# Will this change to a Trainium2 kernel pass its check?

The kernel runs 3 model parts in a row (pe, gru, lumina) on the 8 cores of one Trainium2 chip. It is written with Tile and Bass and kept as a source tree under src/, which a build step joins into one file. The check builds it, runs it in the instruction-level simulator with the race detector on, and compares the outputs with a reference. The source before the change passes.

## The change

~~~diff
--- a/src/pe/attention.py
+++ b/src/pe/attention.py
@@ -21,7 +21,7 @@
     if n == 0:
         s.ht.wait(nc.tensor, 10)
     if n == 1:
-        s.t1.wait(nc.tensor, max(count(turns, "dve", "kq", m) for m in (1, 2)))
+        s.t1.wait(nc.tensor, max(count(turns, "dve", "kq", m) for m in (2, 4)))
     q = slice(BLOCKS[b], BLOCKS[b] + Q)
     for kt in range(2):
         j = 2 * (n % PER) + kt
@@ -40,7 +40,7 @@
     if n % PER == 0:
         s.nd.wait(nc.tensor, 2 * b - 2)
     if n in (0, PER):
-        s.nk.wait(nc.tensor, count(turns, "dve", "XY", 4 if n == 0 else 1))
+        s.nk.wait(nc.tensor, count(turns, "dve", "XY", 6 if n == 0 else 3))
     s.vv.wait(nc.tensor, min(n + 1, 5))
     for kt in range(2):
         j = 2 * (n % PER) + kt
--- a/src/pe/config.py
+++ b/src/pe/config.py
@@ -6,5 +6,5 @@
 FIRST = 512
 G, E = 96, 64
 STEPS, SEQ = 6, 16
-GROUPS = {"K": ((0, 256), (256, 512), (768, 512)), "Q": ((0, 512), (512, 256), (768, 512))}
+GROUPS = {"K": ((0, 256), (256, 512), (768, 256), (1024, 256)), "Q": ((0, 256), (256, 512), (768, 512))}
 
--- a/src/pe/front.py
+++ b/src/pe/front.py
@@ -7,19 +7,20 @@
 def names(op, *numbers):
     return " ".join(f"{op}{n}" for n in numbers)
 LAST = attention.PER * len(attention.BLOCKS)
-PE = """H6 M H14 T0 H7 T1 H6 T2 B K0 T3 T4 x0 V0 Q0 T5 c0 c1 T6 c2 c3 K1 T7 T8 c4 c5 y0 T9 x1 k0 q0 V1 K2 k1 V2 x2 k2
-        s0 V3 s1 s2 w0 V4 s3 w1 Q1 s4 w2 s5 w3 y1 s6 w4 Q2a q1 s7 w5 Q2b s8 w6 s9 w7 y2 s10 w8 s11 w9 q2
-        """ + " ".join(f"s{n + 2} w{n}" for n in range(10, LAST - 2)) + f" w{LAST - 2} w{LAST - 1}"
-ACT = "T0 T1 W T2 B K0 T3 T4 V0 Q0 T5 c0 c1 T6 c2 c3 K1 T7 T8 c4 c5 T9 V1 K2 V2 e0 V3 e1 e2 V4 e3 Q1 e4 e5 e6 e7 Q2 " + names("e", *range(8, LAST))
-DVE = """S0 G0 N0 S1 G1 S2 N1 G2 A W N2 S3 G3 S4 N3 G4 S5 N4 G5 x0 S6 N5 G6 X0 S7 N6 G7 S8 N7 G8 S9 N8 G9 y0 N9
-         x1 Y0 X1 k0 q0 x2 X2 Z0 k1 k2 y1 Y1 Z1 q1 d0 y2 Y2 Z2 q2 d1 d2 d3 d4"""
-POOL = "R0 R1 R2 R3 R4 D0 R5 D1 R6 D2 R7 D3 R8 R9 D4 D5"
+PE = """H14 T0 H3 c0 c1 H3 T1 H3 c2 H3 T2 B K0 T3 Q0 c3 c4 c5 T4 x0 V0 T5 V1 T6 K1 T7 T8 y0 K2 T9 x1 k0 q0
+        x2 K3 V2a x3 V2b k1 k2 k3 s0 Q1a V3a s1 s2 w0 Q1b s3 w1 V3b y1 q1 s4 w2 V4 w3 s5 w4 s6 w5 Q2a s7 s8 w6 Q2b
+        s9 w7 s10 w8 y2 s11 w9 s12 w10 q2 s13 w11
+        """ + " ".join(f"s{n + 2} w{n}" for n in range(12, LAST - 2)) + f" w{LAST - 2} w{LAST - 1}"
+ACT = "T0 c0 c1 T1 c2 W T2 B K0 T3 Q0 c3 c4 c5 T4 V0 T5 V1 T6 K1 T7 T8 K2 T9 K3 V2 e0 e1 e2 Q1 e3 V3 e4 V4 e5 e6 e7 Q2 " + names("e", *range(8, LAST))
+DVE = """S0 G0 N0 S1 G1 S2 N1 G2 A W N2 S3 G3 S4 N3 G4 x0 S5 N4 G5 X0 S6 N5 G6 S7 N6 G7 S8 N7 G8 S9 N8 G9 y0 N9
+         x1 Y0 x2 X1 k0 x3 X2 q0 X3 Z0 k1 k2 k3 y1 q1 Y1 Z1 f0 d0 f1 y2 f2 Y2 Z2 q2 f3 d1 f4 f5 d2 f6 f7 d3 d4"""
+POOL = "R0 D0 D1 R1 D2 R2 D3 D4 R3 D5 R4 R5 R6 R7 R8 R9"
 TURNS = Turns(pe=PE, act=ACT, dve=DVE)
 UNIT = {"K": 0, "Q": 1, "k": 0, "q": 1, "x": 0, "y": 1, "X": 0, "Y": 1}
 def section(tc, a, t, k, ins, stream):
     nc, tk = tc.nc, {}
     s = Sems(tc, "pf", own="ws fg fin", pe="bm tr ct pj rt nr pv st2 po fl qt", act="be ht cs qb vv ex ln qs",
-             dve="vec st ag hr t1 qc ro sq nk kb bd cl fm rc nd", pool="ve rs wo cd bz")
+             dve="vec st ag hr t1 qc ro sq nk kb bd cl fm rc nd wo", pool="ve rs cd bz")
     def pe(order):
         for op, i, part in steps(order):
             m = 2 * i + UNIT.get(op, 0)
@@ -36,7 +37,7 @@
             elif op == "c":
                 qkv.table_block(nc, a, t, k, s, i)
             elif op == "V":
-                qkv.values(nc, a, t, s, TURNS, i)
+                qkv.values(nc, a, t, s, i, part)
             elif op in "KQ":
                 qkv.project(nc, a, t, s, TURNS, m, part)
             elif op in "sw":
@@ -80,6 +81,8 @@
                 qkv.bound(nc, t, s, TURNS, i)
             elif op == "d":
                 attention.divide(nc, a, t, k, s, i)
+            elif op == "f":
+                proj.fold_scale(nc, t, s, stream, tk, i)
             else:
                 qkv.combine(nc, a, t, s, TURNS, m)
     def pool(order):
@@ -94,22 +97,24 @@
     with tc.tile_critical(name="pe_front", done=done):
         tk.update(l_load.cond(nc, t, ins, stream))
         tk.update(load.first(nc, t, ins, stream))
+        load.tables(nc, t, ins, stream, tk, nc.gpsimd, 0)
+        pe("H6 M")
+        mod.silu(nc, a, t, s)
+        nc.scalar.preload_act_table_set("natural_log_exp_and_others")
+        load.tables(nc, t, ins, stream, tk, nc.scalar, 1)
         tk.update(load.second(nc, t, s, ins, stream, tk))
         tk.update(l_load.modulation(nc, t, ins, stream))
         tk.update(load.rows(nc, t, ins, stream))
         s.bz.up(nc.gpsimd.memset(t["bvrow"][:, :], 0.0))
         pool(POOL)
         pe(PE)
-        mod.silu(nc, a, t, s)
-        nc.scalar.preload_act_table_set("natural_log_exp_and_others")
         act(ACT)
         dve(DVE)
         attention.report(nc, a, t, s)
         s.vv.wait(nc.sync, 5)
-        s.ro.wait(nc.sync, 6)
+        s.ro.wait(nc.sync, 7)
         tk["w_mod"].append(l_load.w_mod(nc, t, ins, stream, 2))
         tk["w_down"] = load.down(nc, t, ins, stream, 1)
-        proj.fold_scale(nc, t, s, stream, tk, qkv.count(TURNS, "dve", "kq", 4))
         close(nc, a, s, done, "dve act pe pool", [(s.fg, ["flag", "send"])])
     return tk
 
--- a/src/pe/ln_a.py
+++ b/src/pe/ln_a.py
@@ -13,17 +13,17 @@
     b_a, one = t["gb_a"][:, 1, :], t["ones"][0:1, 0:1]
     for m in range(2):
         for ch in range(c.K):
-            pe.matmul(a.bank(5, 1, at=m), lhsT=t["wraw"][:, m, ch, :], rhs=b_a[:, ch : ch + 1], start=ch == 0, stop=False)
-        pe.matmul(a.bank(5, 1, at=m), lhsT=t["braw"][:, m, :], rhs=one, start=False, stop=True)
-    row = a.bank(5, 128, rows=slice(0, 1), at=64)
+            pe.matmul(a.bank(6, 1, at=m), lhsT=t["wraw"][:, m, ch, :], rhs=b_a[:, ch : ch + 1], start=ch == 0, stop=False)
+        pe.matmul(a.bank(6, 1, at=m), lhsT=t["braw"][:, m, :], rhs=one, start=False, stop=True)
+    row = a.bank(6, 128, rows=slice(0, 1), at=64)
     for ch in range(c.K):
         pe.matmul(row, lhsT=b_a[:, ch : ch + 1], rhs=t["wraw"][:, 2, ch, :], start=ch == 0, stop=False)
     s.bm.up(pe.matmul(row, lhsT=one, rhs=t["braw"][:, 2, :], start=False, stop=True))
 def store_biases(nc, a, t, s):
     s.bm.wait(nc.scalar, 1)
     s.bz.wait(nc.scalar, 1)
-    nc.scalar.copy(t["beff"][:, 0:2], a.bank(5, 2))
-    s.be.up(nc.scalar.copy(t["bvrow"][0:1, :], a.bank(5, 128, rows=slice(0, 1), at=64)))
+    nc.scalar.copy(t["beff"][:, 0:2], a.bank(6, 2))
+    s.be.up(nc.scalar.copy(t["bvrow"][0:1, :], a.bank(6, 128, rows=slice(0, 1), at=64)))
 def scale_weights(nc, t, s, stream, tk, eng, chunks):
     s.vec.wait(eng, 1)
     for ticket in tk["w"]:
--- a/src/pe/load.py
+++ b/src/pe/load.py
@@ -13,8 +13,6 @@
         if i in weights:
             m, name = weights[i]
             k["w"].append(stream.load(sp, t["wraw"][:, m, :, :], ins[name].rearrange("(p j) n -> p j n", j=8)))
-        if i in (4, 5):
-            k["cs"] += rope.load(stream, sp, ins[("pe_cos", "pe_sin")[i - 4]], t["csrow"], i - 4, ((0, 4), (512, 4), (1024, 2)))
     k["gb"] = [stream.load(act, t["gb_a"][:, j, :], ins[name].rearrange("(p j) -> p j", j=8)) for j, name in enumerate(("pe_g_a", "pe_b_a"))]
     k["b"] = [stream.load(act, t["braw"][:, j, :], ins[name][:].partition_broadcast(1)) for j, name in enumerate(("pe_b_q", "pe_b_k", "pe_b_v"))]
     return k
@@ -24,6 +22,8 @@
         nc.sync.dma_start(out=t["xo_g"][16 * s : 16 * s + 16, :], in_=g[s, bass.ds(pid * 16, 16), :])
     for n in range(2):
         nc.sync.dma_start(out=t["xo_e"][64 * n : 64 * n + 64, :], in_=ins["pe_x"][bass.ds(pid * 64, 64), 512 * n : 512 * n + 512])
+def tables(nc, t, ins, stream, tk, queue, j):
+    tk["cs"] += rope.load(stream, queue, ins[("pe_cos", "pe_sin")[j]], t["csrow"], j, ((0, 4), (512, 4), (1024, 2)))
 def second(nc, t, s, ins, stream, tk):
     k = {}
     for ticket in tk["w"] + tk["cs"] + tk["gb"] + tk["b"]:
--- a/src/pe/proj.py
+++ b/src/pe/proj.py
@@ -7,12 +7,10 @@
     return t["bc_" + own][0 : OWN[own], i + 1 if own == "g" else i, :]
 def place(a, own, n=0):
     return a.bank(n, rows=slice(0, 96)) if own == "g" else a.bank(2)
-def fold_scale(nc, t, s, stream, tk, ready):
-    s.ro.wait(nc.gpsimd, ready)
-    stream.need(nc.gpsimd, tk["ls_a"])
-    for ch in range(c.K):
-        stream.need(nc.gpsimd, tk["w_o"][ch // 4])
-        s.wo.up(nc.gpsimd.tensor_tensor(out=t["w_o"][:, ch, :], in0=t["w_o"][:, ch, :], in1=t["bc_g"][:, 0, :], op=ALU.mult))
+def fold_scale(nc, t, s, stream, tk, ch):
+    stream.need(nc.vector, tk["ls_a"])
+    stream.need(nc.vector, tk["w_o"][ch // 4])
+    s.wo.up(nc.vector.tensor_tensor(out=t["w_o"][:, ch, :], in0=t["w_o"][:, ch, :], in1=t["bc_g"][:, 0, :], op=ALU.mult))
 def prepare(nc, t, s, stream, tk):
     for ticket in (tk["b_o"], tk["ls_a"]):
         stream.need(nc.vector, ticket)
--- a/src/pe/qkv.py
+++ b/src/pe/qkv.py
@@ -5,8 +5,11 @@
 ALU = mybir.AluOpType
 AX = mybir.AxisListType
 OPS = ("KQ", "kq", "xy", "XY")
-BANK = (2, 3, 2, 6, 2, 7)
-TURN_BANK = (4, 5, 4, 6, 7, 7)
+BANK = (2, 3, 2, 3, 7, 6, 2)
+TURN_BANK = (4, 5, 4, 7, 5, 6, 7)
+BEFORE = {2: ("XY", 0), 3: ("XY", 1), 6: ("XY", 2)}
+TURN_BEFORE = {2: ("kq", 0), 4: ("kq", 1), 6: ("XY", 4), 3: ("kq", 6), 5: ("XY", 5)}
+V_BANK = 6
 def unit(m):
     name = "Q" if m % 2 else "K"
     return (0 if m % 2 else 1), *c.GROUPS[name][m // 2], name
@@ -35,13 +38,16 @@
     s.ct.wait(nc.scalar, x + 1)
     out = t[("cosT", "sinT")[j]][:, at : at + 128 * w].rearrange("q (p n) -> q p n", n=w)
     s.cs.up(nc.scalar.copy(out, a.bank_bf(4 + x % 2, 128 * w).rearrange("q (n p) -> q p n", n=w)))
+def freed(nc, s, turns, by):
+    if by:
+        ops, m = by
+        (s.nk if ops == "XY" else s.t1).wait(nc.tensor, count(turns, "dve", ops, m))
 def project(nc, a, t, s, turns, m, part=""):
     col, at, n, _ = unit(m)
     s.ws.wait(nc.tensor, 8)
     s.ht.wait(nc.tensor, (at + n) // 128)
-    if m in (2, 4):
-        s.nk.wait(nc.tensor, count(turns, "dve", "XY", m - 2))
-    s.vv.wait(nc.tensor, {3: 5, 5: 4}.get(m, 0))
+    freed(nc, s, turns, BEFORE.get(m))
+    s.vv.wait(nc.tensor, 5 if m == 5 else 0)
     for ch in range(4 if part == "b" else 0, 4 if part == "a" else c.K):
         last = nc.tensor.matmul(a.bank(BANK[m], n), lhsT=t["wqkv"][:, col, ch, :], rhs=t["hT"][:, ch, at : at + n], start=ch == 0, stop=ch == c.K - 1, skip_group_check=True)
     if part != "a":
@@ -55,12 +61,7 @@
     col, at, n, _ = unit(m)
     s.qb.wait(nc.tensor, count(turns, "act", "KQ", m))
     s.cs.wait(nc.tensor, 6)
-    if m == 2:
-        s.t1.wait(nc.tensor, count(turns, "dve", "kq", 0))
-    elif m == 4:
-        s.vv.wait(nc.tensor, 2)
-    elif m in (3, 5):
-        s.nk.wait(nc.tensor, count(turns, "dve", "XY", m))
+    freed(nc, s, turns, TURN_BEFORE.get(m))
     s.rt.up(nc.tensor.matmul(a.bank(TURN_BANK[m], n), lhsT=k.rot, rhs=t["qk0"][:, col, at : at + n], start=True, stop=True, skip_group_check=True))
 def combine(nc, a, t, s, turns, m):
     col, at, n, name = unit(m)
@@ -74,7 +75,7 @@
     s.qc.wait(nc.vector, turn)
     s.ro.up(nc.vector.tensor_tensor(out=t[name][:, cols], in0=q, in1=tmp, op=ALU.add))
 MARGIN = 1 + 1 / 64
-K_ALL, Q_UNITS, OTHER, BIAS, LARGER = 3, 4, 8, 11, 14
+K_ALL, Q_UNITS, OTHER, BIAS, LARGER = 4, 5, 8, 11, 14
 def square(nc, t, s, turns, m):
     col, at, n, _ = unit(m)
     q = t["qk0"][:, col, at : at + n]
@@ -97,28 +98,27 @@
     first = K_ALL if u == 0 else Q_UNITS + u
     n = Q_UNITS + u + 1 - first
     if u == 0:
-        s.nk.wait(v, max(count(turns, "dve", "XY", m) for m in (0, 2, 4)))
-        step(v.tensor_reduce(out=x[:, K_ALL : K_ALL + 1], in_=x[:, 0:3], axis=AX.X, op=ALU.max))
+        s.nk.wait(v, max(count(turns, "dve", "XY", m) for m in (0, 2, 4, 6)))
+        step(v.tensor_reduce(out=x[:, K_ALL : K_ALL + 1], in_=x[:, 0:K_ALL], axis=AX.X, op=ALU.max))
     for h in range(2):
         last = v.tensor_copy(x[64 * h : 64 * h + 64, OTHER : OTHER + n], x[64 - 64 * h : 128 - 64 * h, first : first + n])
     step(last)
     step(v.tensor_tensor(out=x[:, LARGER + 2 - n : LARGER + 2], in0=x[:, first : first + n], in1=x[:, OTHER : OTHER + n], op=ALU.max))
     s.bd.up(v.tensor_scalar(x[:, BIAS + u : BIAS + u + 1], x[:, LARGER + 1 : LARGER + 2], x[:, LARGER : LARGER + 1], -c.SCALE * c.HEAD / 2 * MARGIN, ALU.add, ALU.mult))
-def values(nc, a, t, s, turns, v):
-    if v == 3:
-        s.t1.wait(nc.tensor, count(turns, "dve", "kq", 4))
+def values(nc, a, t, s, v, part=""):
     s.ws.wait(nc.tensor, 8)
     s.ht.wait(nc.tensor, 2 * v + 2)
     s.be.wait(nc.tensor, 1)
-    s.vv.wait(nc.tensor, v - 1)
-    for i in range(2):
-        ps = a.bank(6 + v % 2, 128, at=128 * i)
+    s.vv.wait(nc.tensor, v)
+    for i in {"": (0, 1), "a": (0,), "b": (1,)}[part]:
+        ps = a.bank(V_BANK, 128, at=128 * i)
         for ch in range(c.K):
             nc.tensor.matmul(ps, lhsT=t["hT"][:, ch, 128 * (2 * v + i) : 128 * (2 * v + i) + 128], rhs=t["wqkv"][:, 2, ch, :], start=ch == 0, stop=False)
         last = nc.tensor.matmul(ps, lhsT=t["ones"][:, :], rhs=t["bvrow"][:, :], start=False, stop=True)
-    s.pv.up(last)
+    if part != "a":
+        s.pv.up(last)
 def store_values(nc, a, t, s, v):
     s.pv.wait(nc.scalar, v + 1)
     out = t["V"][:, 2 * v : 2 * v + 2, :].rearrange("p n (x d) -> p n x d", x=3)[:, :, 0::2, :]
-    s.vv.up(nc.scalar.copy(out, a.bank(6 + v % 2, 256).rearrange("p (n x d) -> p n x d", n=2, x=2)))
+    s.vv.up(nc.scalar.copy(out, a.bank(V_BANK, 256).rearrange("p (n x d) -> p n x d", n=2, x=2)))
 
~~~

## Review

The change rewrites the engine orders, the unit groups, the PSUM banks and the loads of the pe front section. How does src/pe/front.py turn the orders into instructions, and which semaphores does it use?

~~~text
$ cat -n src/pe/front.py | sed -n '1,80p'
1	from src.common.sems import Sems, close
2	from src.common.turns import Turns, steps
3	from src.common.warm import warm
4	from src.lumina import load as l_load
5	from src.lumina import mod
6	from src.pe import attention, attention_true_max, ln_a, load, proj, qkv
7	def names(op, *numbers):
8	    return " ".join(f"{op}{n}" for n in numbers)
9	LAST = attention.PER * len(attention.BLOCKS)
10	PE = """H6 M H14 T0 H7 T1 H6 T2 B K0 T3 T4 x0 V0 Q0 T5 c0 c1 T6 c2 c3 K1 T7 T8 c4 c5 y0 T9 x1 k0 q0 V1 K2 k1 V2 x2 k2
11	        s0 V3 s1 s2 w0 V4 s3 w1 Q1 s4 w2 s5 w3 y1 s6 w4 Q2a q1 s7 w5 Q2b s8 w6 s9 w7 y2 s10 w8 s11 w9 q2
12	        """ + " ".join(f"s{n + 2} w{n}" for n in range(10, LAST - 2)) + f" w{LAST - 2} w{LAST - 1}"
13	ACT = "T0 T1 W T2 B K0 T3 T4 V0 Q0 T5 c0 c1 T6 c2 c3 K1 T7 T8 c4 c5 T9 V1 K2 V2 e0 V3 e1 e2 V4 e3 Q1 e4 e5 e6 e7 Q2 " + names("e", *range(8, LAST))
14	DVE = """S0 G0 N0 S1 G1 S2 N1 G2 A W N2 S3 G3 S4 N3 G4 S5 N4 G5 x0 S6 N5 G6 X0 S7 N6 G7 S8 N7 G8 S9 N8 G9 y0 N9
15	         x1 Y0 X1 k0 q0 x2 X2 Z0 k1 k2 y1 Y1 Z1 q1 d0 y2 Y2 Z2 q2 d1 d2 d3 d4"""
16	POOL = "R0 R1 R2 R3 R4 D0 R5 D1 R6 D2 R7 D3 R8 R9 D4 D5"
17	TURNS = Turns(pe=PE, act=ACT, dve=DVE)
18	UNIT = {"K": 0, "Q": 1, "k": 0, "q": 1, "x": 0, "y": 1, "X": 0, "Y": 1}
19	def section(tc, a, t, k, ins, stream):
20	    nc, tk = tc.nc, {}
21	    s = Sems(tc, "pf", own="ws fg fin", pe="bm tr ct pj rt nr pv st2 po fl qt", act="be ht cs qb vv ex ln qs",
22	             dve="vec st ag hr t1 qc ro sq nk kb bd cl fm rc nd", pool="ve rs wo cd bz")
23	    def pe(order):
24	        for op, i, part in steps(order):
25	            m = 2 * i + UNIT.get(op, 0)
26	            if op == "M":
27	                mod.turn_cond(nc, a, t, k, s, stream, tk)
28	            elif op == "T":
29	                ln_a.transpose(nc, a, t, k, s, i)
30	            elif op == "B":
31	                ln_a.biases(nc, a, t, s, stream, tk)
32	            elif op == "H":
33	                warm(nc, a, t, i, 7)
34	            elif op in "xy":
35	                qkv.norms(nc, a, t, k, s, TURNS, m)
36	            elif op == "c":
37	                qkv.table_block(nc, a, t, k, s, i)
38	            elif op == "V":
39	                qkv.values(nc, a, t, s, TURNS, i)
40	            elif op in "KQ":
41	                qkv.project(nc, a, t, s, TURNS, m, part)
42	            elif op in "sw":
43	                (attention.scores if op == "s" else attention.weigh)(nc, a, t, s, TURNS, i)
44	            else:
45	                qkv.rotate(nc, a, t, k, s, TURNS, m)
46	    def act(order):
47	        for op, i, _ in steps(order):
48	            if op == "W":
49	                ln_a.scale_weights(nc, t, s, stream, tk, nc.scalar, range(4))
50	            elif op == "T":
51	                ln_a.evacuate(nc, a, t, s, i)
52	            elif op == "B":
53	                ln_a.store_biases(nc, a, t, s)
54	            elif op == "c":
55	                qkv.store_block(nc, a, t, s, i)
56	            elif op == "V":
57	                qkv.store_values(nc, a, t, s, i)
58	            elif op == "e":
59	                attention.exponentials(nc, a, t, s, i)
60	            else:
61	                qkv.add_bias(nc, a, t, s, TURNS, 2 * i + UNIT[op])
62	    def dve(order):
63	        for op, i, _ in steps(order):
64	            m = 2 * i + UNIT.get(op, 0)
65	            if op == "S":
66	                ln_a.stats(nc, t, s, stream, tk, i)
67	            elif op == "G":
68	                ln_a.aggregate(nc, t, s, i)
69	            elif op == "N":
70	                ln_a.normalize(nc, t, s, i)
71	            elif op == "A":
72	                ln_a.gain(nc, t, s, stream, tk)
73	            elif op == "W":
74	                ln_a.scale_weights(nc, t, s, stream, tk, nc.vector, range(4, 8))
75	            elif op in "xy":
76	                qkv.square(nc, t, s, TURNS, m)
77	            elif op in "XY":
78	                qkv.maximum(nc, a, t, s, TURNS, m)
79	            elif op == "Z":
80	                qkv.bound(nc, t, s, TURNS, i)
~~~

The lines showed that one function per engine steps through an order string and that wo belongs to the pool group before the change. In which order does the rest of src/pe/front.py issue the loads and waits?

~~~text
$ cat -n src/pe/front.py | sed -n '80,125p'
80	                qkv.bound(nc, t, s, TURNS, i)
81	            elif op == "d":
82	                attention.divide(nc, a, t, k, s, i)
83	            else:
84	                qkv.combine(nc, a, t, s, TURNS, m)
85	    def pool(order):
86	        for op, i, _ in steps(order):
87	            if op == "R":
88	                ln_a.rstd(nc, t, k, s, i)
89	            else:
90	                qkv.duplicate(nc, t, s, stream, tk, i)
91	    done = {}
92	    a.used.clear()
93	    attention_true_max.expect_to_skip(tc)
94	    with tc.tile_critical(name="pe_front", done=done):
95	        tk.update(l_load.cond(nc, t, ins, stream))
96	        tk.update(load.first(nc, t, ins, stream))
97	        tk.update(load.second(nc, t, s, ins, stream, tk))
98	        tk.update(l_load.modulation(nc, t, ins, stream))
99	        tk.update(load.rows(nc, t, ins, stream))
100	        s.bz.up(nc.gpsimd.memset(t["bvrow"][:, :], 0.0))
101	        pool(POOL)
102	        pe(PE)
103	        mod.silu(nc, a, t, s)
104	        nc.scalar.preload_act_table_set("natural_log_exp_and_others")
105	        act(ACT)
106	        dve(DVE)
107	        attention.report(nc, a, t, s)
108	        s.vv.wait(nc.sync, 5)
109	        s.ro.wait(nc.sync, 6)
110	        tk["w_mod"].append(l_load.w_mod(nc, t, ins, stream, 2))
111	        tk["w_down"] = load.down(nc, t, ins, stream, 1)
112	        proj.fold_scale(nc, t, s, stream, tk, qkv.count(TURNS, "dve", "kq", 4))
113	        close(nc, a, s, done, "dve act pe pool", [(s.fg, ["flag", "send"])])
114	    return tk
~~~

The previous lines showed the dispatch of steps to qkv, ln_a and attention. Which banks, semaphores and counts does each projection and rotation step in src/pe/qkv.py use?

~~~text
$ cat -n src/pe/qkv.py | sed -n '1,80p'
1	from concourse import mybir
2	from src.common import rope
3	from src.pe import config as c
4	AF = mybir.ActivationFunctionType
5	ALU = mybir.AluOpType
6	AX = mybir.AxisListType
7	OPS = ("KQ", "kq", "xy", "XY")
8	BANK = (2, 3, 2, 6, 2, 7)
9	TURN_BANK = (4, 5, 4, 6, 7, 7)
10	def unit(m):
11	    name = "Q" if m % 2 else "K"
12	    return (0 if m % 2 else 1), *c.GROUPS[name][m // 2], name
13	def group(name, row):
14	    return 2 * max(g for g, (at, _) in enumerate(c.GROUPS[name]) if at <= row) + (name == "Q")
15	def count(turns, engine, ops, m):
16	    return turns(engine, ops, ops[m % 2], m // 2)
17	def duplicate(nc, t, s, stream, tk, x):
18	    stream.need(nc.gpsimd, tk["cs"][x])
19	    j, _, w, tile = block(x)
20	    for h in range(2):
21	        last = rope.duplicate(nc, t["csrow"], t["csdup"], slice(tile, tile + w), j, h)
22	    s.cd.up(last)
23	def block(x):
24	    return x // 3, *((0, 4, 0), (512, 4, 4), (1024, 2, 8))[x % 3]
25	def table_block(nc, a, t, k, s, x):
26	    j, at, w, tile = block(x)
27	    s.cd.wait(nc.tensor, x + 1)
28	    s.cs.wait(nc.tensor, x - 1)
29	    s.be.wait(nc.tensor, 1)
30	    for n in range(w):
31	        last = nc.tensor.transpose(a.bank_bf(4 + x % 2, 128, at=128 * n), t["csdup"][:, j, tile + n, :], k.ident)
32	    s.ct.up(last)
33	def store_block(nc, a, t, s, x):
34	    j, at, w, _ = block(x)
35	    s.ct.wait(nc.scalar, x + 1)
36	    out = t[("cosT", "sinT")[j]][:, at : at + 128 * w].rearrange("q (p n) -> q p n", n=w)
37	    s.cs.up(nc.scalar.copy(out, a.bank_bf(4 + x % 2, 128 * w).rearrange("q (n p) -> q p n", n=w)))
38	def project(nc, a, t, s, turns, m, part=""):
39	    col, at, n, _ = unit(m)
40	    s.ws.wait(nc.tensor, 8)
41	    s.ht.wait(nc.tensor, (at + n) // 128)
42	    if m in (2, 4):
43	        s.nk.wait(nc.tensor, count(turns, "dve", "XY", m - 2))
44	    s.vv.wait(nc.tensor, {3: 5, 5: 4}.get(m, 0))
45	    for ch in range(4 if part == "b" else 0, 4 if part == "a" else c.K):
46	        last = nc.tensor.matmul(a.bank(BANK[m], n), lhsT=t["wqkv"][:, col, ch, :], rhs=t["hT"][:, ch, at : at + n], start=ch == 0, stop=ch == c.K - 1, skip_group_check=True)
47	    if part != "a":
48	        s.pj.up(last)
49	def add_bias(nc, a, t, s, turns, m):
50	    col, at, n, _ = unit(m)
51	    s.be.wait(nc.scalar, 1)
52	    s.pj.wait(nc.scalar, count(turns, "pe", "KQ", m))
53	    s.qb.up(nc.scalar.activation(t["qk0"][:, col, at : at + n], a.bank(BANK[m], n), AF.Identity, bias=t["beff"][:, col : col + 1]))
54	def rotate(nc, a, t, k, s, turns, m):
55	    col, at, n, _ = unit(m)
56	    s.qb.wait(nc.tensor, count(turns, "act", "KQ", m))
57	    s.cs.wait(nc.tensor, 6)
58	    if m == 2:
59	        s.t1.wait(nc.tensor, count(turns, "dve", "kq", 0))
60	    elif m == 4:
61	        s.vv.wait(nc.tensor, 2)
62	    elif m in (3, 5):
63	        s.nk.wait(nc.tensor, count(turns, "dve", "XY", m))
64	    s.rt.up(nc.tensor.matmul(a.bank(TURN_BANK[m], n), lhsT=k.rot, rhs=t["qk0"][:, col, at : at + n], start=True, stop=True, skip_group_check=True))
65	def combine(nc, a, t, s, turns, m):
66	    col, at, n, name = unit(m)
67	    cols, turn = slice(at, at + n), count(turns, "dve", "kq", m)
68	    q, tmp = t["qk0"][:, col, cols], t["rope_tmp"][:, turn % 2, 0:n]
69	    s.cs.wait(nc.vector, 6)
70	    s.ro.wait(nc.vector, turn - 2)
71	    s.rt.wait(nc.vector, count(turns, "pe", "kq", m))
72	    s.t1.up(nc.vector.tensor_tensor(out=tmp, in0=a.bank(TURN_BANK[m], n), in1=t["sinT"][:, cols], op=ALU.mult))
73	    s.qc.up(nc.vector.tensor_tensor(out=q, in0=q, in1=t["cosT"][:, cols], op=ALU.mult))
74	    s.qc.wait(nc.vector, turn)
75	    s.ro.up(nc.vector.tensor_tensor(out=t[name][:, cols], in0=q, in1=tmp, op=ALU.add))
76	MARGIN = 1 + 1 / 64
77	K_ALL, Q_UNITS, OTHER, BIAS, LARGER = 3, 4, 8, 11, 14
78	def square(nc, t, s, turns, m):
79	    col, at, n, _ = unit(m)
80	    q = t["qk0"][:, col, at : at + n]
~~~

Line 29 of src/pe/qkv.py makes table_block wait on the tensor engine for be to reach 1, and the diff leaves that line, while the new PE string puts c0 ahead of B. Hazards: this wait, shared PSUM banks, counts of nk, t1 and ro, the scalar queue, the w_o scaling. Which lines of src/ raise or wait for be?

~~~text
$ grep -rnE '\bbe\b' src
src/pe/front.py:21:    s = Sems(tc, "pf", own="ws fg fin", pe="bm tr ct pj rt nr pv st2 po fl qt", act="be ht cs qb vv ex ln qs",
src/pe/ln_a.py:26:    s.be.up(nc.scalar.copy(t["bvrow"][0:1, :], a.bank(5, 128, rows=slice(0, 1), at=64)))
src/pe/qkv.py:29:    s.be.wait(nc.tensor, 1)
src/pe/qkv.py:51:    s.be.wait(nc.scalar, 1)
src/pe/qkv.py:112:    s.be.wait(nc.tensor, 1)
~~~

What do store_biases and biases in src/pe/ln_a.py wait for, and which banks do the transposes use?

~~~text
$ cat -n src/pe/ln_a.py | sed -n '1,75p'
1	from concourse import mybir
2	from src.common import norm
3	from src.pe import config as c
4	AF = mybir.ActivationFunctionType
5	ALU = mybir.AluOpType
6	def gain(nc, t, s, stream, tk):
7	    stream.need(nc.vector, tk["gb"][0])
8	    s.vec.up(nc.vector.tensor_copy(t["gain"][:, :], t["gb_a"][:, 0, :]))
9	def biases(nc, a, t, s, stream, tk):
10	    pe = nc.tensor
11	    for ticket in [tk["gb"][1]] + tk["w"] + tk["b"]:
12	        stream.need(pe, ticket)
13	    b_a, one = t["gb_a"][:, 1, :], t["ones"][0:1, 0:1]
14	    for m in range(2):
15	        for ch in range(c.K):
16	            pe.matmul(a.bank(5, 1, at=m), lhsT=t["wraw"][:, m, ch, :], rhs=b_a[:, ch : ch + 1], start=ch == 0, stop=False)
17	        pe.matmul(a.bank(5, 1, at=m), lhsT=t["braw"][:, m, :], rhs=one, start=False, stop=True)
18	    row = a.bank(5, 128, rows=slice(0, 1), at=64)
19	    for ch in range(c.K):
20	        pe.matmul(row, lhsT=b_a[:, ch : ch + 1], rhs=t["wraw"][:, 2, ch, :], start=ch == 0, stop=False)
21	    s.bm.up(pe.matmul(row, lhsT=one, rhs=t["braw"][:, 2, :], start=False, stop=True))
22	def store_biases(nc, a, t, s):
23	    s.bm.wait(nc.scalar, 1)
24	    s.bz.wait(nc.scalar, 1)
25	    nc.scalar.copy(t["beff"][:, 0:2], a.bank(5, 2))
26	    s.be.up(nc.scalar.copy(t["bvrow"][0:1, :], a.bank(5, 128, rows=slice(0, 1), at=64)))
27	def scale_weights(nc, t, s, stream, tk, eng, chunks):
28	    s.vec.wait(eng, 1)
29	    for ticket in tk["w"]:
30	        stream.need(eng, ticket)
31	    for ch in chunks:
32	        out, w, g = t["wqkv"][:, :, ch, :], t["wraw"][:, :, ch, :], t["gain"][:, ch : ch + 1]
33	        if eng is nc.scalar:
34	            s.ws.up(eng.activation(out, w, AF.Copy, scale=g))
35	        else:
36	            s.ws.up(eng.tensor_scalar(out, w, g, None, ALU.mult))
37	def stats(nc, t, s, stream, tk, i):
38	    stream.need(nc.vector, tk["x", i])
39	    raw = t["raw"][:, i % 2, :]
40	    for j in range(2):
41	        s.st.up(nc.vector.bn_stats(out=raw[:, 6 * j : 6 * j + 6], in_=t["x"][:, i, 512 * j : 512 * j + 512]))
42	def aggregate(nc, t, s, i):
43	    s.st.wait(nc.vector, 2 * i + 2)
44	    s.ag.up(nc.vector.bn_aggr(out=t["mv"][:, i, :], in_=t["raw"][:, i % 2, :]))
45	def rstd(nc, t, k, s, i):
46	    s.ag.wait(nc.gpsimd, i + 1)
47	    s.rs.up(norm.rstd(nc, t["mv"][:, i, 1:2], t["rs"][:, i : i + 1], k.mhalf[:, 0:1], c.EPS, s.ve))
48	def normalize(nc, t, s, i):
49	    s.rs.wait(nc.vector, i + 1)
50	    s.tr.wait(nc.vector, i - 2)
51	    s.hr.up(norm.normalize(nc, t[f"hrow{i % 3}"][:, :], t["x"][:, i, :], t["mv"][:, i, 0:1], t["rs"][:, i : i + 1]))
52	def transpose(nc, a, t, k, s, i):
53	    s.hr.wait(nc.tensor, i + 1)
54	    s.ht.wait(nc.tensor, i - 1)
55	    ps, h = a.bank_bf(i % 2), t[f"hrow{i % 3}"]
56	    for ch in range(c.K):
57	        last = nc.tensor.transpose(ps[:, 128 * ch : 128 * ch + 128], h[:, ch :: c.K], k.ident)
58	    s.tr.up(last)
59	def evacuate(nc, a, t, s, i):
60	    s.tr.wait(nc.scalar, i + 1)
61	    ps = a.bank_bf(i % 2).rearrange("p (c r) -> p c r", c=c.K)
62	    s.ht.up(nc.scalar.copy(t["hT"][:, :, 128 * i : 128 * i + 128], ps))
~~~

The grep showed line 26 of src/pe/ln_a.py as the one raise of be, behind bm, which biases raises at line 21; line 29 of src/pe/qkv.py waits for be. The orders depend on steps() and on the Sems class; Sems comes from src/common/sems.py. Does wait issue a real instruction wait for a positive value, or can it be skipped?

~~~text
$ cat -n src/common/sems.py | sed -n '1,60p'
1	ENGINES = {"pe": "tensor", "act": "scalar", "dve": "vector", "pool": "gpsimd"}
2	class Sem:
3	    def __init__(self, tc, name):
4	        self.sem = tc.alloc_semaphore(name)
5	        self.n = self.base = 0
6	        self.seen = {}
7	    def rebase(self):
8	        self.base = self.n
9	        return self
10	    def count(self):
11	        return self.n - self.base
12	    def up(self, inst, by=1):
13	        inst.then_inc(self.sem, by)
14	        self.n += by
15	        return self.count()
16	    def wait(self, engine, value):
17	        key = str(engine.engine)
18	        value += self.base
19	        if value > self.base and value > self.seen.get(key, 0):
20	            engine.wait_ge(self.sem, value)
21	            self.seen[key] = value
22	class Sems:
23	    banks = {}
24	    @classmethod
25	    def start(cls):
26	        cls.banks.clear()
27	    def __init__(self, tc, section, own="", **by_engine):
28	        for name in own.split():
29	            setattr(self, name, Sem(tc, f"{section}_{name}"))
30	        for engine, names in by_engine.items():
31	            bank = self.banks.setdefault(engine, [])
32	            for i, name in enumerate(names.split()):
33	                if i == len(bank):
34	                    bank.append(Sem(tc, f"{engine}_{i}"))
35	                assert not hasattr(self, name), name
36	                setattr(self, name, bank[i].rebase())
37	def close(nc, a, s, done, engines, early=(), dram=(), most=None, late=()):
38	    named = [n for _, names in early for n in names]
39	    for sem, names in early:
40	        done[(sem.sem, sem.n)] = a.whole(*names)
41	    if most:
42	        done[(most.sem, most.n)] = a.touched(*named, *late)
43	    for e in engines.split():
44	        s.fin.up(getattr(nc, ENGINES[e]).drain(fusable=True))
45	    done[(s.fin.sem, s.fin.n)] = (a.whole(*late) if most else a.touched(*named)) + list(dram)
~~~

Does steps in src/common/turns.py keep the order of the string, so that c0 really comes before B on the tensor and scalar engines?

~~~text
$ cat -n src/common/turns.py | sed -n '1,30p'
1	def steps(program):
2	    for step in program.split():
3	        part = step[-1] if step[-1] in "ab" and len(step) > 1 else ""
4	        yield step[0], int(step[1 : len(step) - len(part)] or 0), part
5	class Turns:
6	    def __init__(self, **programs):
7	        self.programs = {e: list(steps(p)) for e, p in programs.items()}
8	    def __call__(self, engine, ops, op, number):
9	        n = 0
10	        for o, i, part in self.programs[engine]:
11	            if o in ops and part != "a":
12	                n += 1
13	                if (o, i) == (op, number):
14	                    return n
15	        raise KeyError((engine, op, number))
~~~

Steps keeps the order, and wait issues a wait for any value above base and above the last one seen for that engine. The be semaphore is reused by position between sections through rebase. Which sections build Sems with act names?

~~~text
$ grep -rnE 'Sems\(|Sems\.start|\.section\(|Turns\(' src
src/pe/front.py:17:TURNS = Turns(pe=PE, act=ACT, dve=DVE)
src/pe/front.py:21:    s = Sems(tc, "pf", own="ws fg fin", pe="bm tr ct pj rt nr pv st2 po fl qt", act="be ht cs qb vv ex ln qs",
src/pe/mlp_section.py:9:    s = Sems(tc, "pm", own="ge y fin", pe="mt gt bt lt lp up dn", pool="ld", dve="mc bs lf lw lc fy se gm bb xm lq ls lb lf2")
src/pe/back.py:8:    s = Sems(tc, "pb", own="h2 mv fin", pe="vt mb pj fm tr", act="vec xc", dve="pp st ag fi fo hr", pool="ve rs")
src/gru/section.py:10:    s = Sems(tc, "g", own="ho fin", pe="yt pb pt pr pz pn pe pl dn fm ht", act="r z n hl da", dve="xt dv h t1 t2 zh om on hm yp yl ye fy y st fi fo hr",
src/schedule.py:20:    Sems.start()
src/schedule.py:34:        tk = front.section(tc, a, t, k, ins, stream)
src/schedule.py:41:    back.section(tc, a, t, k, ins, stream, tk)
src/schedule.py:43:    mlp_section.section(tc, a, t, k, ins, stream, tk, every)
src/schedule.py:50:                    body=lambda: gru_section.section(tc, a, t, k, ins, stream, tk, every))
src/lumina/sections.py:6:    s = Sems(tc, "la", own="sd fin", pe="pj pv ms st2 po", act="q0 lr rs ex ln rc", dve="h2 on vs sq qg tt ro")
src/lumina/sections.py:43:    s = Sems(tc, "lo", own="ho fin", pe="pj fm ht", dve="rb m4 xt xm st fi fo hs hr", pool="rv rp")
src/lumina/sections.py:61:    s = Sems(tc, "lm", own="s0 s1 fin", pe="pg pd", act="sg", dve="hd")
src/lumina/sections.py:81:    s = Sems(tc, "lf", own="y fin", pe="pr", dve="yt")
~~~

The grep showed front.section at line 34 of src/schedule.py, after Sems.start at line 20, and several sections with act names, without showing where the lumina sections run. What runs between lines 20 and 34, and can any of it raise the position of be?

~~~text
$ cat -n src/schedule.py | sed -n '1,60p'
1	from src.common import exchange, order
2	from src.common.arena import Arena
3	from src.common.consts import Consts
4	from src.common.first import to_first
5	from src.common.sems import Sems
6	from src.common.stream import Stream
7	from src.gru import out as gru_out
8	from src.gru import section as gru_section
9	from src.gru.plan import PLAN as GRU_PLAN
10	from src.lumina import attention_true_max as l_true_max
11	from src.lumina import mod, sections
12	from src.lumina import out as l_out
13	from src.lumina.plan import EARLY as LUMINA_EARLY
14	from src.lumina.plan import PLAN as LUMINA_PLAN
15	from src.pe import attention_true_max, back, front, load, mlp_section
16	from src.pe import out as pe_out
17	from src.pe.plan import PLAN as PE_PLAN
18	def run(tc, ins, outs):
19	    nc = tc.nc
20	    Sems.start()
21	    a = Arena(nc)
22	    k = Consts(tc, a)
23	    t = a.place(PE_PLAN)
24	    a.place(LUMINA_EARLY)
25	    a.place(GRU_PLAN)
26	    a.place(LUMINA_PLAN)
27	    nc.vector.memset(t["ones"][:, :], 1.0)
28	    nc.vector.memset(t["V"][:, :, 64:128], 1.0)
29	    k.early(nc)
30	    k.sums(nc)
31	    tc.no_sync_barrier()
32	    stream = Stream(tc)
33	    def before_mix():
34	        tk = front.section(tc, a, t, k, ins, stream)
35	        tc.no_sync_barrier()
36	        pid = nc.sync.partition_id()
37	        load.own_rows(nc, t, ins, pid)
38	        attention_true_max.again(tc, a, t, k)
39	        return tk, pid
40	    tk, pid = exchange.scatter(tc, [(t["recv"][:, :, :], t["send"][:, :, :])], body=before_mix)
41	    back.section(tc, a, t, k, ins, stream, tk)
42	    every = mod.gather(tc, t)
43	    mlp_section.section(tc, a, t, k, ins, stream, tk, every)
44	    tc.no_sync_barrier()
45	    pid_act = nc.scalar.partition_id()
46	    y0, y1 = pe_out.buffers(nc), gru_out.buffer(nc)
47	    to_first(tc, pe_out.sends_g(t, y0[0]), [y0[0][:, :]], "y0")
48	    tc.no_sync_barrier()
49	    exchange.gather(tc, t["hn_all"][:, :, :, :], t["hn_own"][:, :, :], "R p q i -> S p R q i", hold=True,
50	                    body=lambda: gru_section.section(tc, a, t, k, ins, stream, tk, every))
51	    tc.no_sync_barrier()
52	    to_first(tc, pe_out.sends_e(t, y0[1]) + gru_out.sends(t, y1), [y0[1][:, :], y1[:, :]], "y1")
53	    flag = l_true_max.load_flag(nc, t)
54	    def before_heads():
55	        sections.attend(tc, a, t, k, stream, tk)
56	        l_true_max.again(tc, a, t, k, flag)
57	    exchange.scatter(tc, [(t["lrecv"][:, :, :, :], t["lsend"][:, :, :, :])], "R p S n i -> S p R n i", before_heads)
58	    sections.project(tc, a, t, k, stream, tk)
59	    arrived = exchange.gather(tc, t["lh2_all"][:, :, :, :], t["lh2_own"][:, :, :], "R p q i -> S p R q i")
60	    for store in (*pe_out.store(nc, y0, outs[0], pid == 0), nc.sync.dma_start(out=outs[1][:, :], in_=y1[:, :], cond=pid == 0)):
~~~

The front section is the first to run, so be starts at zero. pe("H6 M") now runs ahead of silu and the table loads on the scalar queue. Does src/lumina/mod.py make turn_cond and silu wait on each other in a way that this order keeps?

~~~text
$ cat -n src/lumina/mod.py | sed -n '1,40p'
1	from concourse import mybir
2	from src.common import exchange
3	from src.common.arena import F32
4	from src.lumina import config as c
5	AF = mybir.ActivationFunctionType
6	ALU = mybir.AluOpType
7	def turn_cond(nc, a, t, k, s, stream, tk):
8	    stream.need(nc.tensor, tk["cond"])
9	    s.qt.up(nc.tensor.transpose(a.bank_bf(6, 12), t["lvrow"][:, :], k.ident[0:12, 0:12]))
10	def silu(nc, a, t, s):
11	    s.qt.wait(nc.scalar, 1)
12	    s.qs.up(nc.scalar.activation(t["condb"][:, :], a.bank_bf(6, 12), AF.Silu))
13	def product(nc, a, t, s, stream, tk, chunks):
14	    for ch in chunks:
15	        stream.need(nc.tensor, tk["w_mod"][ch // 4])
16	        for n in range(3):
17	            last = nc.tensor.matmul(a.bank(7, c.W, rows=slice(32 * n, 32 * n + 1)), lhsT=t["condb"][:, ch : ch + 1], rhs=t["w_mod"][:, ch, c.W * n : c.W * n + c.W], start=ch == 0, stop=False)
18	def bias(nc, a, t, s, stream, tk):
19	    for n in range(3):
20	        row = slice(32 * n, 32 * n + 1)
21	        stream.need(nc.tensor, tk["b_mod"][n])
22	        last = nc.tensor.matmul(a.bank(7, c.W, rows=row), lhsT=t["ones"][row, 0:1], rhs=t["bmod"][row, :], start=False, stop=True)
23	    s.mb.up(last)
24	def store(nc, a, t, s):
25	    s.mb.wait(nc.scalar, 1)
26	    for n in range(3):
27	        row = slice(32 * n, 32 * n + 1)
28	        s.mv.up(nc.scalar.copy(t["modv"][row, :], a.bank(7, c.W, rows=row)))
29	def gather(tc, t):
30	    every = tc.nc.dram_tensor("mod_all", [8, 3, c.W], F32)
31	    exchange.gather(tc, every[:, :, :], t["modv"][0:65:32, :], "R p f -> S R p f")
32	    return every[:, :, :]
33	def columns(nc, a, t, k, s, stream, ticket):
34	    stream.need(nc.tensor, ticket)
35	    s.mt.up(nc.tensor.transpose(a.bank(0, 72), t["modrow"][:, :], k.ident32[0:72, 0:72]))
36	def store_columns(nc, a, t, s):
37	    s.mt.wait(nc.vector, 1)
38	    ps = a.bank(0, 72)
39	    nc.vector.tensor_copy(t["modT"][:, :], ps)
40	    nc.vector.tensor_copy(t["modb"][:, :], ps)
~~~

Turn_cond needs the cond load, silu waits for qt, which turn_cond raises, and both use bank 6, so the early pe("H6 M") fits. The cycle through be stands. The reads of the norms are not in the lines of src/pe/qkv.py read so far. Which bank do norms, maximum and bound use in src/pe/qkv.py?

~~~text
$ cat -n src/pe/qkv.py | sed -n '77,125p'
77	K_ALL, Q_UNITS, OTHER, BIAS, LARGER = 3, 4, 8, 11, 14
78	def square(nc, t, s, turns, m):
79	    col, at, n, _ = unit(m)
80	    q = t["qk0"][:, col, at : at + n]
81	    s.qb.wait(nc.vector, count(turns, "act", "KQ", m))
82	    if m > 1:
83	        s.nr.wait(nc.vector, count(turns, "pe", "xy", m - 2))
84	    s.sq.up(nc.vector.tensor_tensor(out=t[f"sq{m % 2}"][:, 0:n], in0=q, in1=q, op=ALU.mult))
85	def norms(nc, a, t, k, s, turns, m):
86	    n = unit(m)[2]
87	    s.sq.wait(nc.tensor, count(turns, "dve", "xy", m))
88	    s.nr.up(nc.tensor.matmul(a.bank(BANK[m], n), lhsT=k.head_mean, rhs=t[f"sq{m % 2}"][:, 0:n], start=True, stop=True, skip_group_check=True))
89	def maximum(nc, a, t, s, turns, m):
90	    n, at = unit(m)[2], (Q_UNITS if m % 2 else 0) + m // 2
91	    s.nr.wait(nc.vector, count(turns, "pe", "xy", m))
92	    s.nk.up(nc.vector.tensor_reduce(out=t["ksm"][:, at : at + 1], in_=a.bank(BANK[m], n), axis=AX.X, op=ALU.max))
93	def bound(nc, t, s, turns, u):
94	    v, x = nc.vector, t["ksm"]
95	    s.nk.wait(v, count(turns, "dve", "XY", 2 * u + 1))
96	    step = lambda inst: s.kb.wait(v, s.kb.up(inst))
97	    first = K_ALL if u == 0 else Q_UNITS + u
98	    n = Q_UNITS + u + 1 - first
99	    if u == 0:
100	        s.nk.wait(v, max(count(turns, "dve", "XY", m) for m in (0, 2, 4)))
101	        step(v.tensor_reduce(out=x[:, K_ALL : K_ALL + 1], in_=x[:, 0:3], axis=AX.X, op=ALU.max))
102	    for h in range(2):
103	        last = v.tensor_copy(x[64 * h : 64 * h + 64, OTHER : OTHER + n], x[64 - 64 * h : 128 - 64 * h, first : first + n])
104	    step(last)
105	    step(v.tensor_tensor(out=x[:, LARGER + 2 - n : LARGER + 2], in0=x[:, first : first + n], in1=x[:, OTHER : OTHER + n], op=ALU.max))
106	    s.bd.up(v.tensor_scalar(x[:, BIAS + u : BIAS + u + 1], x[:, LARGER + 1 : LARGER + 2], x[:, LARGER : LARGER + 1], -c.SCALE * c.HEAD / 2 * MARGIN, ALU.add, ALU.mult))
107	def values(nc, a, t, s, turns, v):
108	    if v == 3:
109	        s.t1.wait(nc.tensor, count(turns, "dve", "kq", 4))
110	    s.ws.wait(nc.tensor, 8)
111	    s.ht.wait(nc.tensor, 2 * v + 2)
112	    s.be.wait(nc.tensor, 1)
113	    s.vv.wait(nc.tensor, v - 1)
114	    for i in range(2):
115	        ps = a.bank(6 + v % 2, 128, at=128 * i)
116	        for ch in range(c.K):
117	            nc.tensor.matmul(ps, lhsT=t["hT"][:, ch, 128 * (2 * v + i) : 128 * (2 * v + i) + 128], rhs=t["wqkv"][:, 2, ch, :], start=ch == 0, stop=False)
118	        last = nc.tensor.matmul(ps, lhsT=t["ones"][:, :], rhs=t["bvrow"][:, :], start=False, stop=True)
119	    s.pv.up(last)
120	def store_values(nc, a, t, s, v):
121	    s.pv.wait(nc.scalar, v + 1)
122	    out = t["V"][:, 2 * v : 2 * v + 2, :].rearrange("p n (x d) -> p n x d", x=3)[:, :, 0::2, :]
123	    s.vv.up(nc.scalar.copy(out, a.bank(6 + v % 2, 256).rearrange("p (n x d) -> p n x d", n=2, x=2)))
~~~

Norms and maximum reuse the unit's own BANK entry, square guards only the sq tile by nr, and the ksm columns 0 to 3, 4, 5 to 7, 8, 11 and 14 keep apart in the new layout. Does the run stop at c0 on the wait for be, as the lines read so far indicate?

## Verdict

1. The change moves c0, c1 and c2 ahead of B on the tensor engine (PE) and the scalar engine (ACT), and moves the bias sums from bank 5 to bank 6.
2. Before, c0 followed B on both engines. Line 29 of src/pe/qkv.py makes table_block wait on the tensor engine for be to reach 1. In the old order it issued nothing: V0, ahead of c0 on PE, had already waited for be at line 112, and wait skips a value already seen for the engine. V0's wait already held c1 in bank 5 behind store_biases. The diff leaves line 29.
3. The grep over src/ shows one raise of be, line 26 of src/pe/ln_a.py, in store_biases. Line 23 makes it wait for bm, which line 21 raises in biases, the PE step B.
4. In the new PE order c0 stands before B, so c0 waits for be, be for bm, and bm for a B queued behind c0. On ACT, c0 also waits for ct at line 35, ahead of its B. Steps in src/common/turns.py keep the string order, and wait in src/common/sems.py issues the wait. src/schedule.py runs this section first, so be starts at zero.
5. Silu and M share bank 6 with B, but T2 waits for ht 1, which ACT raises after silu: closed.
6. Still open, not worked through to the end: banks 2 to 7 under the new BEFORE tables, and w_o scaling on the vector engine. Each lies behind the stall.
7. The cycle weighs most: deadlock.

Forecast: deadlock.

## The check

~~~text
tile_stack_pe_gru_lumina.py: 50 modules, 2193 lines
E   concourse.bass_interp.DeadlockException: Deadlock detected!
Core 6 deadlocked waiting for Sem116 (act_0), sem=0 is_ge 1 in I-473
Core 6 deadlocked waiting for Sem107 (pe_2), sem=0 is_ge 1 in I-1063
Core 6 deadlocked waiting for Sem119 (act_3), sem=0 is_ge 1 in I-1249
Core 6 deadlocked waiting for Sem126 (dve_2), sem=5 is_ge 6 in I-426
Core 6 deadlocked waiting for Sem127 (dve_3), sem=4 is_ge 10 in I-366
(cores stuck: [0, 1, 2, 3, 4, 5, 6, 7]; every core's waits and its program are in check.log)
1 failed
~~~

## Finding the cause

The run stops with act_0 at zero where one is needed, pe_2 stuck, and vector waits behind it, which fits the forecast cycle. Where do instructions I-473, I-1063 and I-1249 stand in check.log?

~~~text
$ grep -rnE 'I-(473|1063|1249|426|366)\b' check.log
18: Core 6 deadlocked waiting for Sem116 (act_0), sem=0 is_ge 1 in instruction I-473
19: Core 6 deadlocked waiting for Sem107 (pe_2), sem=0 is_ge 1 in instruction I-1063
20: Core 6 deadlocked waiting for Sem119 (act_3), sem=0 is_ge 1 in instruction I-1249
21: Core 6 deadlocked waiting for Sem126 (dve_2), sem=5 is_ge 6 in instruction I-426
22: Core 6 deadlocked waiting for Sem127 (dve_3), sem=4 is_ge 10 in instruction I-366
263: Core 7 deadlocked waiting for Sem116 (act_0), sem=0 is_ge 1 in instruction I-473
264: Core 7 deadlocked waiting for Sem107 (pe_2), sem=0 is_ge 1 in instruction I-1063
265: Core 7 deadlocked waiting for Sem119 (act_3), sem=0 is_ge 1 in instruction I-1249
266: Core 7 deadlocked waiting for Sem126 (dve_2), sem=5 is_ge 6 in instruction I-426
267: Core 7 deadlocked waiting for Sem127 (dve_3), sem=4 is_ge 10 in instruction I-366
509: Core 0 deadlocked waiting for Sem116 (act_0), sem=0 is_ge 1 in instruction I-473
510: Core 0 deadlocked waiting for Sem107 (pe_2), sem=0 is_ge 1 in instruction I-1063
511: Core 0 deadlocked waiting for Sem119 (act_3), sem=0 is_ge 1 in instruction I-1249
512: Core 0 deadlocked waiting for Sem126 (dve_2), sem=5 is_ge 6 in instruction I-426
513: Core 0 deadlocked waiting for Sem127 (dve_3), sem=4 is_ge 10 in instruction I-366
994: Core 2 deadlocked waiting for Sem116 (act_0), sem=0 is_ge 1 in instruction I-473
995: Core 2 deadlocked waiting for Sem107 (pe_2), sem=0 is_ge 1 in instruction I-1063
996: Core 2 deadlocked waiting for Sem119 (act_3), sem=0 is_ge 1 in instruction I-1249
997: Core 2 deadlocked waiting for Sem126 (dve_2), sem=5 is_ge 6 in instruction I-426
998: Core 2 deadlocked waiting for Sem127 (dve_3), sem=4 is_ge 10 in instruction I-366
2408: Core 1 deadlocked waiting for Sem116 (act_0), sem=0 is_ge 1 in instruction I-473
2409: Core 1 deadlocked waiting for Sem107 (pe_2), sem=0 is_ge 1 in instruction I-1063
2410: Core 1 deadlocked waiting for Sem119 (act_3), sem=0 is_ge 1 in instruction I-1249
2411: Core 1 deadlocked waiting for Sem126 (dve_2), sem=5 is_ge 6 in instruction I-426
(80 lines in all)
~~~

With the wait for be gone from table_block, c0 can run before B, so cosT is written earlier than before; the new POOL string also moves D0 and D1, which write csdup, forward. Where does src/pe place them, and which other tiles share the bytes?

~~~text
$ grep -rnE . src/pe/plan.py
1:from src.common.arena import BF, F32, I32
2:PLAN = {
3:    "x": ("A", 0, (128, 10, 1024), BF),
4:    "hT": ("A", 20480, (128, 8, 1280), BF),
5:    "wraw": ("A", 40960, (128, 3, 8, 128), BF),
6:    "wqkv": ("A", 47104, (128, 3, 8, 128), BF),
7:    "hrow0": ("A", 53248, (128, 1024), BF),
8:    "hrow1": ("A", 55296, (128, 1024), BF),
9:    "hrow2": ("D", 30720, (128, 1024), BF),
10:    "qk0": ("A", 57344, (128, 2, 1280), BF),
11:    "csrow": ("A", 62464, (128, 2, 10, 32), BF),
12:    "w_down": ("A", 0, (128, 32, 1024), BF),
13:    "w_up0": ("B", 0, (128, 8, 2048), BF),
14:    "w_up1": ("B", 32768, (128, 8, 2048), BF),
15:    "w_o": ("C", 0, (128, 8, 1024), BF),
16:    "vec": ("D", 3136, (128, 48), F32),
17:    "gain": ("D", 3328, (128, 8), F32),
18:    "gb_a": ("D", 3424, (128, 2, 8), BF),
19:    "mv": ("D", 3456, (128, 16, 2), F32),
20:    "rs": ("D", 3584, (128, 16), F32),
21:    "beff": ("D", 3648, (128, 4), F32),
22:    "raw": ("D", 3680, (128, 2, 12), F32),
23:    "ksm": ("D", 3360, (128, 16), F32),
24:    "fm": ("D", 3808, (128, 8), F32),
25:    "flag": ("D", 3840, (1, 1), I32),
26:    "fmx": ("D", 2912, (128, 2, 3), F32),
27:    "cosT": ("D", 4096, (128, 1280), BF),
28:    "sinT": ("D", 6656, (128, 1280), BF),
29:    "Q": ("D", 9216, (128, 1280), BF),
30:    "K": ("D", 11776, (128, 1280), BF),
31:    "csdup": ("D", 19456, (128, 2, 10, 128), BF),
32:    "V": ("D", 14336, (128, 10, 192), BF),
33:    "bvrow": ("D", 18176, (128, 128), BF),
34:    "braw": ("D", 28672, (1, 3, 128), BF),
35:    "sq0": ("D", 25600, (128, 512), BF),
36:    "sq1": ("D", 26624, (128, 512), BF),
37:    "rope_tmp": ("D", 32768, (128, 2, 512), BF),
38:    "PT": ("D", 19456, (128, 3, 1024), BF),
39:    "nmx": ("D", 27648, (128, 10, 2), BF),
40:    "nmT": ("D", 28160, (128, 256), BF),
(63 lines in all)
~~~

I-473 is the tensor transpose from csdup that waits for act_0, I-1063 the scalar copy to cosT. In the plan csdup lies under PT at D 19456 and w_down spans A from 0. Who else reads wo, fold_scale, K_ALL, unit groups or the banks of V?

~~~text
$ grep -rnE '\bwo\b|fold_scale|K_ALL|GROUPS|V_BANK|BEFORE|group\(|s\.be\.wait|bank\(5|bank\(6' src
src/pe/proj.py:10:def fold_scale(nc, t, s, stream, tk, ch):
src/pe/proj.py:13:    s.wo.up(nc.vector.tensor_tensor(out=t["w_o"][:, ch, :], in0=t["w_o"][:, ch, :], in1=t["bc_g"][:, 0, :], op=ALU.mult))
src/pe/config.py:9:GROUPS = {"K": ((0, 256), (256, 512), (768, 256), (1024, 256)), "Q": ((0, 256), (256, 512), (768, 512))}
src/pe/mlp.py:32:        last = nc.tensor.matmul(a.bank(6, rows=slice(64 * n, 64 * n + 64)), lhsT=t["hid"][:, i, 96:160], rhs=t["w_down"][:, i, 512 * n : 512 * n + 512], start=i == 0, stop=i == M - 1)
src/pe/front.py:23:             dve="vec st ag hr t1 qc ro sq nk kb bd cl fm rc nd wo", pool="ve rs cd bz")
src/pe/front.py:85:                proj.fold_scale(nc, t, s, stream, tk, i)
src/pe/ln_a.py:16:            pe.matmul(a.bank(6, 1, at=m), lhsT=t["wraw"][:, m, ch, :], rhs=b_a[:, ch : ch + 1], start=ch == 0, stop=False)
src/pe/ln_a.py:17:        pe.matmul(a.bank(6, 1, at=m), lhsT=t["braw"][:, m, :], rhs=one, start=False, stop=True)
src/pe/ln_a.py:18:    row = a.bank(6, 128, rows=slice(0, 1), at=64)
src/pe/ln_a.py:25:    nc.scalar.copy(t["beff"][:, 0:2], a.bank(6, 2))
src/pe/ln_a.py:26:    s.be.up(nc.scalar.copy(t["bvrow"][0:1, :], a.bank(6, 128, rows=slice(0, 1), at=64)))
src/pe/attention.py:18:    units = (group("Q", BLOCKS[b]), group("K", 256 * (n % PER)))
src/pe/attention.py:32:    u = group("Q", BLOCKS[n // PER]) // 2
src/pe/qkv.py:10:BEFORE = {2: ("XY", 0), 3: ("XY", 1), 6: ("XY", 2)}
src/pe/qkv.py:11:TURN_BEFORE = {2: ("kq", 0), 4: ("kq", 1), 6: ("XY", 4), 3: ("kq", 6), 5: ("XY", 5)}
src/pe/qkv.py:12:V_BANK = 6
src/pe/qkv.py:15:    return (0 if m % 2 else 1), *c.GROUPS[name][m // 2], name
src/pe/qkv.py:16:def group(name, row):
src/pe/qkv.py:17:    return 2 * max(g for g, (at, _) in enumerate(c.GROUPS[name]) if at <= row) + (name == "Q")
src/pe/qkv.py:32:    s.be.wait(nc.tensor, 1)
src/pe/qkv.py:49:    freed(nc, s, turns, BEFORE.get(m))
src/pe/qkv.py:57:    s.be.wait(nc.scalar, 1)
src/pe/qkv.py:64:    freed(nc, s, turns, TURN_BEFORE.get(m))
src/pe/qkv.py:78:K_ALL, Q_UNITS, OTHER, BIAS, LARGER = 4, 5, 8, 11, 14
src/pe/qkv.py:98:    first = K_ALL if u == 0 else Q_UNITS + u
src/pe/qkv.py:102:        step(v.tensor_reduce(out=x[:, K_ALL : K_ALL + 1], in_=x[:, 0:K_ALL], axis=AX.X, op=ALU.max))
src/pe/qkv.py:111:    s.be.wait(nc.tensor, 1)
src/pe/qkv.py:114:        ps = a.bank(V_BANK, 128, at=128 * i)
src/pe/qkv.py:123:    s.vv.up(nc.scalar.copy(out, a.bank(V_BANK, 256).rearrange("p (n x d) -> p n x d", n=2, x=2)))
src/gru/out.py:22:            last = nc.tensor.matmul(a.bank(6, c.OUT_W, rows=slice(32 * g, 32 * g + 32)), lhsT=t["glast"][:, q, :], rhs=t["gw_o"][:, q, at : at + c.OUT_W], start=q == 0, stop=q == c.K - 1, skip_group_check=True)
src/gru/out.py:40:    s.yl.up(nc.vector.tensor_tensor(out=t["gyl"][:, :], in0=a.bank(6, c.OUT_W), in1=t["gxl"][:, :], op=ALU.add))
src/lumina/qkv.py:38:    nc.tensor.matmul(a.bank(5 if n == 2 else 6, 256 * n), lhsT=k.head_mean, rhs=cols("lsq"), start=True, stop=True, skip_group_check=True)
src/lumina/qkv.py:39:    rot = a.bank(7, 512) if n == 2 else a.bank(6, 256, at=256)
src/lumina/qkv.py:46:    s.lr.up(nc.scalar.activation(tmp, a.bank(5 if n == 2 else 6, 256 * n), AF.Ln, bias=k.eps6[:, 0:1]))
src/lumina/qkv.py:52:    rot = (a.bank(7, 512) if n == 2 else a.bank(6, 256, at=256)).rearrange("p (j q) -> p j q", j=n)
~~~

How does table_block read in the changed src/pe/qkv.py?

~~~text
$ cat -n src/pe/qkv.py | sed -n '22,66p'
22	    j, _, w, tile = block(x)
23	    for h in range(2):
24	        last = rope.duplicate(nc, t["csrow"], t["csdup"], slice(tile, tile + w), j, h)
25	    s.cd.up(last)
26	def block(x):
27	    return x // 3, *((0, 4, 0), (512, 4, 4), (1024, 2, 8))[x % 3]
28	def table_block(nc, a, t, k, s, x):
29	    j, at, w, tile = block(x)
30	    s.cd.wait(nc.tensor, x + 1)
31	    s.cs.wait(nc.tensor, x - 1)
32	    s.be.wait(nc.tensor, 1)
33	    for n in range(w):
34	        last = nc.tensor.transpose(a.bank_bf(4 + x % 2, 128, at=128 * n), t["csdup"][:, j, tile + n, :], k.ident)
35	    s.ct.up(last)
36	def store_block(nc, a, t, s, x):
37	    j, at, w, _ = block(x)
38	    s.ct.wait(nc.scalar, x + 1)
39	    out = t[("cosT", "sinT")[j]][:, at : at + 128 * w].rearrange("q (p n) -> q p n", n=w)
40	    s.cs.up(nc.scalar.copy(out, a.bank_bf(4 + x % 2, 128 * w).rearrange("q (n p) -> q p n", n=w)))
41	def freed(nc, s, turns, by):
42	    if by:
43	        ops, m = by
44	        (s.nk if ops == "XY" else s.t1).wait(nc.tensor, count(turns, "dve", ops, m))
45	def project(nc, a, t, s, turns, m, part=""):
46	    col, at, n, _ = unit(m)
47	    s.ws.wait(nc.tensor, 8)
48	    s.ht.wait(nc.tensor, (at + n) // 128)
49	    freed(nc, s, turns, BEFORE.get(m))
50	    s.vv.wait(nc.tensor, 5 if m == 5 else 0)
51	    for ch in range(4 if part == "b" else 0, 4 if part == "a" else c.K):
52	        last = nc.tensor.matmul(a.bank(BANK[m], n), lhsT=t["wqkv"][:, col, ch, :], rhs=t["hT"][:, ch, at : at + n], start=ch == 0, stop=ch == c.K - 1, skip_group_check=True)
53	    if part != "a":
54	        s.pj.up(last)
55	def add_bias(nc, a, t, s, turns, m):
56	    col, at, n, _ = unit(m)
57	    s.be.wait(nc.scalar, 1)
58	    s.pj.wait(nc.scalar, count(turns, "pe", "KQ", m))
59	    s.qb.up(nc.scalar.activation(t["qk0"][:, col, at : at + n], a.bank(BANK[m], n), AF.Identity, bias=t["beff"][:, col : col + 1]))
60	def rotate(nc, a, t, k, s, turns, m):
61	    col, at, n, _ = unit(m)
62	    s.qb.wait(nc.tensor, count(turns, "act", "KQ", m))
63	    s.cs.wait(nc.tensor, 6)
64	    freed(nc, s, turns, TURN_BEFORE.get(m))
65	    s.rt.up(nc.tensor.matmul(a.bank(TURN_BANK[m], n), lhsT=k.rot, rhs=t["qk0"][:, col, at : at + n], start=True, stop=True, skip_group_check=True))
66	def combine(nc, a, t, s, turns, m):
~~~

The grep showed no reader of wo outside the front section, and the K and Q groups reach scores through group. Line 32 of the changed qkv.py still holds the tensor wait for be. Does dropping that line let the kernel run through and pass?

All eight cores stop with the tensor instruction I-473 waiting for act_0 to reach 1. I-473 is a transpose from csdup, so it comes from table_block in src/pe/qkv.py, where line 32 waits for be. The grep shows one raise of be, line 26 of src/pe/ln_a.py, behind bm, which the tensor engine raises in step B. The new PE string in src/pe/front.py puts c0 before B, so be needs B and B stands behind c0. The scalar engine stops at I-1063, the copy to cosT, waiting for pe_2. Before the change V0's wait for be, ahead of c0, already held the tables in bank 5 behind the read of the bias sums there; those sums moved to bank 6, so the tables no longer share a bank with them.

~~~diff
--- a/src/pe/qkv.py
+++ b/src/pe/qkv.py
@@ -29,7 +29,6 @@
     j, at, w, tile = block(x)
     s.cd.wait(nc.tensor, x + 1)
     s.cs.wait(nc.tensor, x - 1)
-    s.be.wait(nc.tensor, 1)
     for n in range(w):
         last = nc.tensor.transpose(a.bank_bf(4 + x % 2, 128, at=128 * n), t["csdup"][:, j, tile + n, :], k.ident)
     s.ct.up(last)
~~~

The kernel likely passes. The table blocks use banks 4 and 5 and are ordered by cd, ct and cs alone, while the bias sums lie in bank 6, where V0 still waits for be at line 111 before it overwrites them. A race in the new bank tables is the remaining risk, and it is judged unlikely.

~~~text
tile_stack_pe_gru_lumina.py: 50 modules, 2192 lines
Relative error of output 0 in the simulator: 3.136e-03
Relative error of output 1 in the simulator: 4.563e-03
Relative error of output 2 in the simulator: 5.006e-03
1 passed
~~~

## Why

In the changed kernel, the PE string in src/pe/front.py puts table block c0 ahead of step B. In c0, table_block of src/pe/qkv.py makes the tensor engine wait for be (act_0) to reach 1. The one raise of be, in store_biases of src/pe/ln_a.py, waits for bm, which biases raises in step B, queued behind c0. The first run bears this out: all eight cores are listed as stuck, and core 6 shows I-473 waiting for act_0 at zero. With only that wait removed from table_block, and the new orders and banks kept, the kernel passed.

In these runs the kernel stopped where a tensor-engine wait for be stood ahead of B, and held where each such wait stood behind B, as in the source before the change and in the version that passed.

Read before the verdict: src/pe/front.py:1-80, src/pe/front.py:80-125, src/pe/qkv.py:1-80, src/pe/ln_a.py:1-75, src/common/sems.py:1-60, src/common/turns.py:1-30, src/schedule.py:1-60, src/lumina/mod.py:1-40, src/pe/qkv.py:77-125.
